# Will this change to a Trainium2 kernel pass its check?

The kernel runs 3 model parts in a row (sana, mpt1b, qwenmoe) on the 8 cores of one Trainium2 chip. It is written with Tile and Bass and kept as a source tree under src/, which a build step joins into one file. The check builds it, runs it in the instruction-level simulator with the race detector on, and compares the outputs with a reference. The source before the change passes.

## The change

~~~diff
--- a/src/common/stream.py
+++ b/src/common/stream.py
@@ -8,6 +8,7 @@
 class Stream:
     def __init__(self, kn):
         self.kn, self.tc, self.nc, self.turn = kn, kn.tc, kn.nc, 0
+        self.waiting = []
         self.ring = [kn.tc.alloc_semaphore(f"stream{i}") for i in range(RING)]
     def load(self, pieces, queue=None):
         queue = queue or self.nc.sync
@@ -21,8 +22,15 @@
                 for sem, (_, loads) in zip(sems, group):
                     for dst, src in loads:
                         queue.dma_start(out=dst, in_=src, **cut(src)).then_inc(sem, 16)
-    def hold(self, event):
-        hold(self.kn, self.nc.sync, event, "loads keep clear of the exchange")
+    def hold(self, *event):
+        hold(self.kn, self.nc.sync, self.kn[("event", *event)], "loads keep clear of the exchange")
+    def later(self, pieces):
+        self.waiting += pieces
+    def drip(self, *event, count=1):
+        now, self.waiting = self.waiting[:count], self.waiting[count:]
+        if now:
+            self.hold(*event)
+            self.load(now)
 class Weights:
     def __init__(self, kn, name, cuts, columns):
         self.cuts, self.tiles = list(zip(cuts, cuts[1:])), []
--- a/src/mpt1b/qkv.py
+++ b/src/mpt1b/qkv.py
@@ -5,12 +5,17 @@
 def prepare(kn):
     kn.keep("m_v", [P, SLOTS, COLS], BF16)
     kn.keep("m_kt", [P, HEADS, SLOTS * P], BF16)
-def project(kn, s):
+def begin(kn, s):
     accs = [kn.psum("acc", [P, COLS], F32) for _ in range(3)]
-    r = kn["m_rstd", ("x3", s)][:]
-    weights = [[kn[f"mpt1b_{n}"][k] for k in range(KT)] for n in "qkv"]
-    kn.kept["event", "m_qkv", s] = accumulate(kn, [kn["g1"][:, s, k, :] for k in range(KT)], [(a[:], w) for a, w in zip(accs, weights)])
-    qk = kn.tile("m_qk", [P, 2 * COLS], BF16)
+    multiply(kn, s, accs, range(KT // 2))
+    return accs
+def multiply(kn, s, accs, ks):
+    weights = [[kn[f"mpt1b_{n}"][k] for k in ks] for n in "qkv"]
+    outs = [(a[:], w) for a, w in zip(accs, weights)]
+    return accumulate(kn, [kn["g1"][:, s, k, :] for k in ks], outs, first=ks[0] == 0, last=ks[-1] == KT - 1)
+def finish(kn, s, accs):
+    kn.kept["event", "m_qkv", s] = multiply(kn, s, accs, range(KT // 2, KT))
+    r, qk = kn["m_rstd", ("x3", s)][:], kn.tile("m_qk", [P, 2 * COLS], BF16)
     kn.nc.vector.tensor_scalar(out=qk[:, 0:COLS], in0=accs[0][:], scalar1=r, scalar2=SCALE, op0=ALU.mult, op1=ALU.mult)
     kn.evac.scale(qk[:, COLS:], accs[1][:], r, "act")
     kn.evac.scale(kn["m_v"][:, s, :], accs[2][:], r, "act")
--- a/src/sana/down.py
+++ b/src/sana/down.py
@@ -6,7 +6,7 @@
     kn.keep("x3", [P, 4, COLS], BF16)
     kn.nc.gpsimd.memset(kn["g0"][96:P, :, HID_KT - 1, :], 1.0)
 def down(kn, s):
-    acc = project(kn, kn["g0"], kn["sana_wdown"], s, [HID_P] * (HID_KT - 1) + [HID_P + 1])
+    acc = project(kn, "down", kn["g0"], kn["sana_wdown"], s, [HID_P] * (HID_KT - 1) + [HID_P + 1])
     x3 = kn["x3"][:, s, :]
     kn.nc.vector.tensor_tensor(out=x3, in0=kn["res"][:, s, :], in1=acc[:], op=ALU.add)
     if s < 3:
--- a/src/sana/ln1.py
+++ b/src/sana/ln1.py
@@ -26,13 +26,13 @@
     return xn
 def turn(kn, chunk, slots, xs, engines):
     nc, vec, dst = kn.nc, kn["ln1_vec"], kn["g1"]
-    ps = kn.psum("tp", [P, len(chunk), 2, P], BF16)
+    ps = kn.psum("tp", [P, len(chunk), len(slots), P], BF16)
     for k in chunk:
         n = min(P, D - k * P)
         for j, xn in enumerate(xs):
             nc.tensor.transpose(out=ps[0:n, k - chunk[0], j, :], in_=xn[:, k * P : k * P + n], identity=kn.const.ident[:])
     for i, k in enumerate(chunk):
         n = min(P, D - k * P)
-        at = dst[0:n, slots[0] : slots[0] + 2, k, :]
+        at = dst[0:n, slots[0] : slots[-1] + 1, k, :]
         kn.evac.affine(at, ps[0:n, i, :, :], vec[0:n, k : k + 1], vec[0:n, KT + k : KT + k + 1], engines[i % len(engines)])
 
--- a/src/sana/loads.py
+++ b/src/sana/loads.py
@@ -1,7 +1,7 @@
 from src.common import split
-from src.common.base import CORES, P
+from src.common.base import P
 from src.common.stream import Weights
-from src.sana.config import COLS, D, FIRST, HID_KT, HID_P, HW, KT, RUNS, TWICE, head_cols
+from src.sana.config import COLS, D, FIRST, HID_KT, HID_P, HW, KT, RUNS, head_cols
 PARTS = ((slice(0, split.MAIN), split.main_cols), (slice(split.MAIN, COLS), split.tail_cols))
 def heads(kn, names, cuts):
     cols, out = head_cols(kn.pid), []
@@ -31,21 +31,12 @@
             if j == HID_KT:
                 yield t[HID_P : HID_P + 1, j - i - 1, at], b[cols].unsqueeze(0)
     return Weights(kn, "sana_wdown", cuts, COLS).pieces(loads)
-def output(kn):
+def output(kn, cuts=(0, 8, KT)):
     w = kn.ins["sana_w_o"]
-    weights = Weights(kn, "sana_wo", (0, 16, KT), COLS)
-    body, end = weights.tiles
-    for r in TWICE:
-        kn.nc.gpsimd.memset(end[16 * r : 16 * r + 16, :, :], 0.0)
     def loads(i, j, t):
         for at, of in PARTS:
-            cols = of(kn.pid)
-            for a, b in RUNS if j < KT else ():
-                src = w[FIRST[a] : FIRST[a] + HW * (b - a), cols].rearrange("(r i) n -> i r n", i=HW)
-                for c in range(2):
-                    yield t[:, 2 * a + c : 2 * b : 2, at], src[c * P : (c + 1) * P]
-            for r in range(CORES) if j == KT else ():
-                if r not in TWICE:
-                    yield t[16 * r : 16 * r + 16, :, at], w[FIRST[r] + 256 : FIRST[r] + HW, cols].rearrange("(p a) n -> p a n", a=2)
-    return weights.pieces(loads)
+            for a, b in RUNS:
+                src = w[FIRST[a] : FIRST[a] + HW * (b - a), of(kn.pid)].rearrange("(p k) n -> p k n", k=KT)
+                yield t[16 * a : 16 * b, :, at], src[:, i:j, :]
+    return Weights(kn, "sana_wo", cuts, COLS).pieces(loads)
 
--- a/src/sana/mix.py
+++ b/src/sana/mix.py
@@ -1,6 +1,8 @@
-from src.common.base import ALU, F32, P
+import concourse.bass as bass
+from src.common.base import ALU, CORES, F32, P
 from src.common.columns import send, turn
-from src.sana.config import DEN_EPS, E, HEADS, HW
+from src.common.stream import piece
+from src.sana.config import DEN_EPS, E, HEADS, HW, TWICE
 def mix(kn, s, qt):
     nc = kn.nc
     ps = kn.psum("aux", [P, HW + 16], F32)
@@ -12,11 +14,19 @@
     inv = kn.tile("den", [P, HEADS], F32)
     nc.vector.tensor_scalar(out=inv[:], in0=den, scalar1=DEN_EPS, scalar2=None, op0=ALU.add)
     nc.vector.reciprocal(out=inv[:], in_=inv[:])
+    nc.vector.tensor_tensor(out=inv[:, HEADS - 1 :], in0=inv[:, HEADS - 1 :], in1=kn["keep_last"][:], op=ALU.mult)
     out = kn["rows"].next()
     num = ps[:, 0:HW].rearrange("p (h e) -> p h e", e=E)
     by = inv[:].unsqueeze(2).to_broadcast([P, HEADS, E])
     nc.vector.tensor_tensor(out=out[:, 0:HW].rearrange("p (h e) -> p h e", e=E), in0=num, in1=by, op=ALU.mult)
     return out
 def send_mix(kn, s, rows):
-    send(kn, ("mix", s), kn["g0"][:, s], turn(kn, rows, "cols", 3, "act"), tail=E)
+    send(kn, ("mix", s), kn["g0"][:, s], turn(kn, rows[:, 0:HW], "cols", 3, "act", ways=3), spread=16)
+def prepare(kn):
+    nc, by_core = kn.nc, kn.tile("by_core", [P, CORES], F32)
+    nc.gpsimd.memset(by_core[:], 1.0)
+    for r in TWICE:
+        nc.gpsimd.memset(by_core[:, r : r + 1], 0.0)
+    keep = kn.keep("keep_last", [P, 1], F32)
+    kn.stream.load([piece(keep, (keep[:], by_core[:, bass.ds(kn.pid, 1)]))])
 
--- a/src/sana/oproj.py
+++ b/src/sana/oproj.py
@@ -14,7 +14,7 @@
     res = kn.keep("res", [P, 4, COLS], F32)
     kn.nc.gpsimd.tensor_tensor(out=res[:], in0=kn["x_own"][:], in1=kn["b_o"][:].unsqueeze(1).to_broadcast([P, 4, COLS]), op=ALU.add)
 def project_out(kn, s):
-    acc = project(kn, kn["g0"], kn["sana_wo"], s, [P] * KT)
+    acc = project(kn, "o", kn["g0"], kn["sana_wo"], s, [P] * KT)
     x2 = kn["res"][:, s, :]
     kn.nc.vector.tensor_tensor(out=x2, in0=x2, in1=acc[:], op=ALU.add)
     norm.send_stats(kn, ("x2", s), x2)
--- a/src/sana/plan.py
+++ b/src/sana/plan.py
@@ -7,6 +7,6 @@
     "sana_qt": ("b", 5120, 2), "state": ("b", 6656, 1), "key_sum": ("b", 7424, 1), "den": ("b", 7456, 2), "scaled": ("b", 7520, 1),
     "xn": ("c", 0, 2), "res": ("c", 0, 1), "x3": ("c", 4480, 1),
     "rows0": ("c", 6720, 1), "rows1": ("c", 7488, 1), "rows2": ("c", 8256, 1), "rows3": ("c", 9024, 1), "rows4": ("c", 9792, 1),
-    "sana_g_m": ("d", 0, 1), "sana_b_m": ("d", 576, 1), "x_own": ("kt", 0, 1), "b_o": ("kt", 2240, 1),
+    "by_core": ("b", 8640, 1), "keep_last": ("b", 8672, 1), "sana_g_m": ("d", 0, 1), "sana_b_m": ("d", 576, 1), "x_own": ("kt", 0, 1), "b_o": ("kt", 2240, 1),
 }
 
--- a/src/sana/project.py
+++ b/src/sana/project.py
@@ -1,8 +1,8 @@
 from src.common.base import F32, P
 from src.common.matmul import accumulate
 from src.sana.config import COLS
-def project(kn, buf, w, s, rows):
+def project(kn, name, buf, w, s, rows):
     acc = kn.psum("acc", [P, COLS], F32)
-    accumulate(kn, [buf[0:n, s, k, :] for k, n in enumerate(rows)], [(acc[:], [w[k][0:n] for k, n in enumerate(rows)])])
+    kn.kept["event", name, s] = accumulate(kn, [buf[0:n, s, k, :] for k, n in enumerate(rows)], [(acc[:], [w[k][0:n] for k, n in enumerate(rows)])])
     return acc
 
--- a/src/sana/qkv.py
+++ b/src/sana/qkv.py
@@ -15,12 +15,12 @@
     return [kn["g1"][0 : k_rows(k), s, k, :] for k in ks]
 def weights(kn, name, ks):
     return [kn[f"sana_w{name}"][k][0 : k_rows(k)] for k in ks]
-def keys_values(kn, slots, xs, engines, between=()):
+def keys_values(kn, slots, turns, between=()):
     accs = [[kn.psum("acc", [P, HW], F32) for _ in range(2)] for _ in slots]
-    ln1.turn(kn, ln1.CHUNKS[0], slots, xs, ("act", "dve"))
     for i, ks in enumerate(ln1.CHUNKS):
-        if i + 1 < len(ln1.CHUNKS):
-            ln1.turn(kn, ln1.CHUNKS[i + 1], slots, xs, engines)
+        for c in (0, 1) if i == 0 else (i + 1,):
+            for one, xs, engines in turns if c < len(ln1.CHUNKS) else ():
+                ln1.turn(kn, ln1.CHUNKS[c], one, xs, engines)
         for s, (pk, pv) in zip(slots, accs):
             outs = [(pk[:], weights(kn, "k", ks)), (pv[:], weights(kn, "v", ks))]
             accumulate(kn, operands(kn, s, ks), outs, first=i == 0, last=ks[-1] == KT - 1)
@@ -31,7 +31,7 @@
         kn.evac.copy(kn["sana_v"][:, s, :], pv[:], "dve")
 def queries(kn, s):
     pq, ks = kn.psum("acc", [P, HW], F32), range(KT)
-    accumulate(kn, operands(kn, s, ks), [(pq[:], weights(kn, "q", ks))])
+    kn.kept["event", "q", s] = accumulate(kn, operands(kn, s, ks), [(pq[:], weights(kn, "q", ks))])
     q = kn["rows"].next()
     kn.evac.relu(q[:, 0:HW], pq[:], "act")
     return q
--- a/src/sana/up.py
+++ b/src/sana/up.py
@@ -22,7 +22,7 @@
 def send_normal(kn, s, h):
     send(kn, ("h2", s), kn["g1"][:, s], turn(kn, h, "cols", 3, "act", ways=2), tail=TAIL, spread=16)
 def up(kn, s):
-    acc = project(kn, kn["g1"], kn["sana_wup"], s, [P] * 16 + [96, 97])
+    acc = project(kn, "up", kn["g1"], kn["sana_wup"], s, [P] * 16 + [96, 97])
     h = kn["rows"].next()
     kn.nc.scalar.activation(out=h[:, 0:COLS], in_=acc[:], func=ACTF.Gelu_apprx_tanh)
     return h
--- a/src/schedule.py
+++ b/src/schedule.py
@@ -13,26 +13,29 @@
 from src.sana import down, ln1, loads, mix, oproj, qkv, state, up
 def head(kn):
     load = kn.stream.load
-    load([ln1.load(kn, 0), ln1.vector_loads(kn), ln1.load(kn, 1), ln1.load(kn, 2), ln1.load(kn, 3)], kn.nc.scalar)
+    load([ln1.load(kn, 0), ln1.vector_loads(kn), ln1.load(kn, 1)], kn.nc.scalar)
     load(loads.heads(kn, "kv", (0, 4, 8, 12, 17)))
+    load([ln1.load(kn, 2), ln1.load(kn, 3)])
     load(loads.heads(kn, "q", (0, 8, 17)))
     xs = [ln1.normal(kn, s) for s in range(2)]
     vectors.turn(kn, "ln1_vec", kn["vec_rows"])
     for prepare in (ln1.bias_rows, qkv.prepare):
         prepare(kn)
     later = []
-    qkv.keys_values(kn, (0, 1), xs, ("act",), [lambda: later.append(ln1.normal(kn, 2)), lambda: later.append(ln1.normal(kn, 3))])
+    between = [lambda: later.append(ln1.normal(kn, 2)), lambda: later.append(ln1.normal(kn, 3))]
+    qkv.keys_values(kn, (0, 1), [((0,), xs[:1], ("act", "dve")), ((1,), xs[1:], ("act",))], between)
     load(oproj.residual_loads(kn))
     load(loads.output(kn))
     load(up.vector_loads(kn))
     load(loads.up(kn))
-    for prepare in (state.prepare, down.prepare, keys.prepare, attend.prepare, kn.const.attention):
+    load(loads.down(kn))
+    for prepare in (state.prepare, mix.prepare, down.prepare, keys.prepare, attend.prepare, kn.const.attention):
         prepare(kn)
-    load(loads.down(kn))
     load(norms.gain_loads(kn) + attend.slope_loads(kn))
-    load(mpt_loads.qkv(kn))
-    qkv.keys_values(kn, (2, 3), later, ("act", "dve"))
+    qkv.keys_values(kn, (2, 3), [((2, 3), later, ("act", "dve"))])
 def sana(kn):
+    drip = kn.stream.drip
+    kn.stream.later(mpt_loads.qkv(kn))
     qs, mixes = {}, {}
     qkv.prepare_rows(kn)
     oproj.residual(kn)
@@ -47,55 +50,59 @@
     mix.send_mix(kn, 2, mixes[2])
     mixes[3] = mix.mix(kn, 3, qkv.turn_queries(kn, qs[3]))
     mix.send_mix(kn, 3, mixes[3])
-    oproj.project_out(kn, 0)
-    oproj.project_out(kn, 1)
-    oproj.project_out(kn, 2)
+    for s in range(3):
+        oproj.project_out(kn, s)
+    drip("o", 1)
     up.send_normal(kn, 0, up.second_norm(kn, 0))
     oproj.project_out(kn, 3)
-    up.send_normal(kn, 1, up.second_norm(kn, 1))
-    up.send_normal(kn, 2, up.second_norm(kn, 2))
-    up.send_normal(kn, 3, up.second_norm(kn, 3))
+    drip("o", 3)
+    for s in range(1, 4):
+        up.send_normal(kn, s, up.second_norm(kn, s))
     hs = {0: up.up(kn, 0)}
     for s in range(1, 4):
         hs[s] = up.up(kn, s)
         up.send_hidden(kn, s - 1, hs[s - 1])
+    drip("up", 1)
     up.send_hidden(kn, 3, hs[3])
-    down.down(kn, 0)
-    down.down(kn, 1)
-    down.down(kn, 2)
+    drip("up", 3)
+    for s in range(3):
+        down.down(kn, s)
+    drip("down", 1)
     norms.send_normal(kn, "h1", 0, norms.first(kn, 0))
     down.down(kn, 3)
+    drip("down", 3)
     norms.send_normal(kn, "h1", 1, norms.first(kn, 1))
     norms.send_normal(kn, "h1", 2, norms.first(kn, 2))
 def mpt1b(kn):
     mpt_qkv.prepare(kn)
     mpt_oproj.prepare(kn)
-    qk, ps = {}, {}
-    qk[0] = mpt_qkv.project(kn, 0)
+    accs, ps = {0: mpt_qkv.begin(kn, 0)}, {}
+    qk = {0: mpt_qkv.finish(kn, 0, accs[0])}
     attend.slope_rows(kn)
-    kn.stream.hold(kn["event", "m_qkv", 0])
+    kn.stream.hold("m_qkv", 0)
     kn.stream.load(mpt_loads.output(kn))
     kn.stream.load(mpt_loads.up(kn))
     for s in range(3):
         if s < 2:
-            qk[s + 1] = mpt_qkv.project(kn, s + 1)
+            accs[s + 1] = mpt_qkv.begin(kn, s + 1)
         mpt_qkv.turn_qk(kn, s, qk[s])
         ps[s] = [attend.scores(kn, s, h) for h in range(2)]
-        if s:
-            attend.send_mix(kn, s - 1, ps[s - 1])
+        if s < 2:
+            qk[s + 1] = mpt_qkv.finish(kn, s + 1, accs[s + 1])
+            attend.send_mix(kn, s, ps[s])
+    mpt_oproj.project(kn, 0)
     attend.send_mix(kn, 2, ps[2])
-    for s in range(3):
+    kn.stream.later(mpt_loads.down(kn))
+    kn.stream.drip("m_o", 0, count=2)
+    for s in range(1, 3):
         mpt_oproj.project(kn, s)
+    kn.stream.drip("m_o", 2, count=2)
     for s in range(3):
         norms.send_normal(kn, "m_h2", s, norms.second(kn, s))
     hs = {0: mpt_mlp.up(kn, 0)}
-    kn.stream.hold(kn["event", "m_up", 0])
-    kn.stream.load(mpt_loads.down(kn))
+    kn.stream.drip("m_up", 0, count=4)
     kn.stream.load(keys.load(kn, i) for i in range(4))
     hs[1] = mpt_mlp.up(kn, 1)
-    for s in range(4):
-        down.send_rows(kn, s)
-        down.store(kn, s)
     mpt_mlp.turn_hidden(kn, 0, hs[0])
     mpt_mlp.down(kn, 0)
     for i, engine in enumerate(("act", "dve", "act", "dve")):
@@ -103,9 +110,12 @@
     kn.stream.load(keys.load(kn, i) for i in range(4, 8))
     kn.stream.load(q_loads.small(kn))
     kn.stream.load(q_loads.qkv(kn))
-    kn.stream.load(q_loads.values(kn))
     mpt_mlp.turn_hidden(kn, 1, hs[1])
     mpt_mlp.down(kn, 1)
+    for s in range(4):
+        down.send_rows(kn, s)
+        down.store(kn, s)
+    kn.stream.load(q_loads.values(kn))
     out.reduce(kn, 0)
     q_norm.send_normal(kn)
     hs[2] = mpt_mlp.up(kn, 2)
~~~

## Review

The diff adds tiles by_core and keep_last to src/sana/plan.py at ("b", 8640) and ("b", 8672), and rewires sends in src/sana/mix.py. The diff shows no sizes of the neighbours. This look reads src/sana/plan.py: which tiles lie in areas b and c, and at which offsets?

~~~text
$ cat -n src/sana/plan.py | sed -n '1,20p'
1	W = 280 * 18 * 2
2	QKV = 288 * 18 * 2
3	PLACES = {
4	    "sana_wk": ("r1", 0, 1), "sana_wv": ("r1", QKV, 1), "sana_wq": ("r1", 2 * QKV, 1),
5	    "sana_wo": ("r2", 0, 1), "sana_wup": ("r2", W, 1), "sana_wdown": ("r2", 2 * W, 1),
6	    "sana_k": ("b", 0, 1), "sana_v": ("b", 2304, 1), "cols": ("b", 0, 5),
7	    "sana_qt": ("b", 5120, 2), "state": ("b", 6656, 1), "key_sum": ("b", 7424, 1), "den": ("b", 7456, 2), "scaled": ("b", 7520, 1),
8	    "xn": ("c", 0, 2), "res": ("c", 0, 1), "x3": ("c", 4480, 1),
9	    "rows0": ("c", 6720, 1), "rows1": ("c", 7488, 1), "rows2": ("c", 8256, 1), "rows3": ("c", 9024, 1), "rows4": ("c", 9792, 1),
10	    "sana_g_m": ("d", 0, 1), "sana_b_m": ("d", 576, 1), "x_own": ("kt", 0, 1), "b_o": ("kt", 2240, 1),
11	}
~~~

Line 7 shows area b with den at 7456, scaled at 7520, so by_core at 8640 sits after scaled; line 8 puts xn and res in area c at 0 and x3 at 4480. Area sizes are not shown. This look greps PLACES, the name of the table in that file: which file gives each area its size?

~~~text
$ grep -rnE 'PLACES|AREAS|"b":|"c":|"kt":|SIZES|def (psum|tile|keep|place)\b' src
src/mpt1b/plan.py:2:PLACES = {
src/main.py:19:        kn = Kernel(tc, ins, outs, Arena(tc, stack, memory.REGIONS, memory.PLACES, memory.BANKS))
src/qwenmoe/plan.py:2:PLACES = {
src/sana/plan.py:3:PLACES = {
src/common/arena.py:12:    def tile(self, name, shape, dtype, part=None, at=0):
src/common/arena.py:19:    def psum(self, tag, shape, dtype):
src/common/kernel.py:11:    def keep(self, name, shape, dtype, slot=None):
src/memory.py:1:from src.mpt1b.plan import PLACES as MPT1B
src/memory.py:2:from src.qwenmoe.plan import PLACES as QWENMOE
src/memory.py:3:from src.sana.plan import PLACES as SANA
src/memory.py:8:    "kt": 16384,
src/memory.py:16:    "b": 11264,
src/memory.py:17:    "c": 10560,
src/memory.py:27:PLACES = COMMON | SANA | MPT1B | QWENMOE
src/build.py:181:    def place(name):
~~~

The last result shows area b is 11264 bytes and area c 10560 at src/memory.py lines 16 and 17, with PSUM tags passed as memory.BANKS in src/main.py line 19. This look reads src/memory.py whole: how many PSUM buffers have tags acc, tp and aux?

~~~text
$ cat -n src/memory.py | sed -n '1,50p'
1	from src.mpt1b.plan import PLACES as MPT1B
2	from src.qwenmoe.plan import PLACES as QWENMOE
3	from src.sana.plan import PLACES as SANA
4	REGIONS = {
5	    "g0": 20480,
6	    "g1": 20480,
7	    "x": 17920,
8	    "kt": 16384,
9	    "st": 2624,
10	    "r1": 32768,
11	    "r2": 32768,
12	    "r3": 24576,
13	    "r4": 8192,
14	    "con": 3712,
15	    "a": 8192,
16	    "b": 11264,
17	    "c": 10560,
18	    "d": 2688,
19	}
20	COMMON = {
21	    "g0": ("g0", 0, 1), "g1": ("g1", 0, 1), "x": ("x", 0, 1), "stats": ("st", 0, 1),
22	    "ident": ("con", 0, 1), "block": ("con", 256, 1), "causal": ("con", 512, 1),
23	    "vec_rows": ("con", 768, 1), "ln1_vec": ("con", 1024, 1), "ln_stats": ("con", 1184, 2),
24	    "sum16": ("con", 1440, 1), "odd16": ("con", 1472, 1), "ones": ("con", 1504, 1), "half": ("con", 1536, 1),
25	    "stat_out": ("con", 1568, 6), "mean_var": ("con", 1760, 4), "rstd": ("con", 1888, 2),
26	}
27	PLACES = COMMON | SANA | MPT1B | QWENMOE
28	BANKS = {"acc": (0, 4), "tp": (4, 2), "aux": (6, 2)}
~~~

Line 28 of src/memory.py gives acc 4 banks, tp 2 and aux 2, and line 8 of src/sana/plan.py gives xn 2 buffers. The diff calls ln1.normal for slots 2 and 3 in between while slots 0 and 1 are turned separately. This look reads src/sana/ln1.py: what does normal allocate, and does turn read xn after a later normal?

~~~text
$ cat -n src/sana/ln1.py | sed -n '1,45p'
1	from src.common import norm, vectors
2	from src.common.base import ALU, BF16, F32, P
3	from src.common.stream import piece
4	from src.sana.config import D, EPS, KT, SLOTS
5	PARTS, PART = 5, 448
6	CHUNKS = tuple(range(k, min(k + 4, KT)) for k in range(0, KT, 4))
7	def load(kn, s):
8	    t = kn["x", s]
9	    return piece(t, (t[:], kn.ins["sana_x"][SLOTS[s] : SLOTS[s] + P, :]))
10	def vector_loads(kn):
11	    def rows(v):
12	        return [v[0 : 17 * P].rearrange("(k p) -> k p", p=P), v[17 * P : D]]
13	    return vectors.loads(kn, "vec_rows", rows(kn.ins["sana_g_a"]) + rows(kn.ins["sana_b_a"]))
14	def bias_rows(kn):
15	    for p in (64, 96):
16	        kn.nc.gpsimd.memset(kn["g1"][p : p + 1, :, KT - 1, :], 1.0)
17	def normal(kn, s):
18	    nc, x = kn.nc, kn["x", s]
19	    st = kn.tile("ln_stats", [P, PARTS, 6], F32)
20	    for i in range(PARTS):
21	        nc.vector.bn_stats(out=st[:, i, :], in_=x[:, i * PART : (i + 1) * PART])
22	    mv, r = norm.moments(kn, st[:].rearrange("p a b -> p (a b)")), kn.tile("rstd", [P, 1], F32)
23	    norm.rstd(kn, r[:], mv[:, 1:2], EPS)
24	    xn = kn.tile("xn", [P, D], BF16)
25	    nc.vector.tensor_scalar(out=xn[:], in0=x[:], scalar1=mv[:, 0:1], scalar2=r[:], op0=ALU.subtract, op1=ALU.mult)
26	    return xn
27	def turn(kn, chunk, slots, xs, engines):
28	    nc, vec, dst = kn.nc, kn["ln1_vec"], kn["g1"]
29	    ps = kn.psum("tp", [P, len(chunk), 2, P], BF16)
30	    for k in chunk:
31	        n = min(P, D - k * P)
32	        for j, xn in enumerate(xs):
33	            nc.tensor.transpose(out=ps[0:n, k - chunk[0], j, :], in_=xn[:, k * P : k * P + n], identity=kn.const.ident[:])
34	    for i, k in enumerate(chunk):
35	        n = min(P, D - k * P)
36	        at = dst[0:n, slots[0] : slots[0] + 2, k, :]
37	        kn.evac.affine(at, ps[0:n, i, :, :], vec[0:n, k : k + 1], vec[0:n, KT + k : KT + k + 1], engines[i % len(engines)])
~~~

The readers of xn and the places of normal depend on the loop of keys_values that the diff rewrites, and the lines printed so far do not show where between is called. This look reads src/sana/qkv.py: at which step does between run?

~~~text
$ cat -n src/sana/qkv.py | sed -n '1,60p'
1	from src.common.base import BF16, F32, P
2	from src.common.columns import turn
3	from src.common.matmul import accumulate
4	from src.common.rows import Padded
5	from src.sana import ln1
6	from src.sana.config import COLS, HW, KT
7	def prepare(kn):
8	    kn.keep("sana_k", [P, 4, HW], BF16)
9	    kn.keep("sana_v", [P, 4, HW], BF16)
10	def prepare_rows(kn):
11	    kn.kept["rows"] = Padded(kn, "rows", COLS, 5)
12	def k_rows(k):
13	    return P if k < KT - 1 else 65
14	def operands(kn, s, ks):
15	    return [kn["g1"][0 : k_rows(k), s, k, :] for k in ks]
16	def weights(kn, name, ks):
17	    return [kn[f"sana_w{name}"][k][0 : k_rows(k)] for k in ks]
18	def keys_values(kn, slots, xs, engines, between=()):
19	    accs = [[kn.psum("acc", [P, HW], F32) for _ in range(2)] for _ in slots]
20	    ln1.turn(kn, ln1.CHUNKS[0], slots, xs, ("act", "dve"))
21	    for i, ks in enumerate(ln1.CHUNKS):
22	        if i + 1 < len(ln1.CHUNKS):
23	            ln1.turn(kn, ln1.CHUNKS[i + 1], slots, xs, engines)
24	        for s, (pk, pv) in zip(slots, accs):
25	            outs = [(pk[:], weights(kn, "k", ks)), (pv[:], weights(kn, "v", ks))]
26	            accumulate(kn, operands(kn, s, ks), outs, first=i == 0, last=ks[-1] == KT - 1)
27	        for step in between[i : i + 1]:
28	            step()
29	    for s, (pk, pv) in zip(slots, accs):
30	        kn.evac.relu(kn["sana_k"][:, s, :], pk[:], "act")
31	        kn.evac.copy(kn["sana_v"][:, s, :], pv[:], "dve")
32	def queries(kn, s):
33	    pq, ks = kn.psum("acc", [P, HW], F32), range(KT)
34	    accumulate(kn, operands(kn, s, ks), [(pq[:], weights(kn, "q", ks))])
35	    q = kn["rows"].next()
36	    kn.evac.relu(q[:, 0:HW], pq[:], "act")
37	    return q
38	def turn_queries(kn, q):
39	    return turn(kn, q, "sana_qt", 3, "dve")
~~~

Line 27 calls between after step i, so ln1.normal(2) is issued at i=0 while turns of chunks 2 to 4 of xs[0] follow. Hazards named: a DVE wait ahead of DVE evacuations of tp, acc banks held across begin and finish, by_core overlap, drip waits, sana_wo row order. This look reads src/common/arena.py: when does a rotated xn buffer or tp bank come free?

~~~text
$ cat -n src/common/arena.py | sed -n '1,50p'
1	import concourse.bass as bass
2	from src.common.base import width
3	BANK = 2048
4	class Arena:
5	    def __init__(self, tc, stack, regions, places, banks):
6	        self.start, at = {}, 0
7	        for name, size in regions.items():
8	            self.start[name], at = (at, size), at + size
9	        self.places, self.banks = places, banks
10	        self.sbuf = stack.enter_context(tc.sbuf_pool(name="arena", bufs=1))
11	        self.bank = stack.enter_context(tc.tile_pool(name="banks", bufs=1, space=bass.MemoryType.PSUM))
12	    def tile(self, name, shape, dtype, part=None, at=0):
13	        region, offset, bufs = self.places[name]
14	        start, size = self.start[region]
15	        slot = -(-width(shape, dtype) // 32) * 32
16	        assert offset + at + bufs * slot <= size, f"{name}: {offset + at} + {bufs} x {slot} bytes in {region} of {size}"
17	        tag = name if part is None else f"{name}_{part}"
18	        return self.sbuf.tile(shape, dtype, name=tag, tag=tag, bufs=bufs, offset=start + offset + at)
19	    def psum(self, tag, shape, dtype):
20	        first, bufs = self.banks[tag]
21	        assert width(shape, dtype) <= BANK, f"{tag}: {shape} is more than a bank"
22	        return self.bank.tile(shape, dtype, name=tag, tag=tag, bufs=bufs, offset=first * BANK)
~~~

Line 18 of src/common/arena.py makes xn a tagged tile of 2 rotating buffers and line 22 does the same for tp banks; when they are freed those lines did not show. The diff gives slot 0 the engines act and dve. This look asks which engine affine uses for each name, from the class behind kn.evac.

~~~text
$ grep -rnE 'class Evac|def affine|def relu|def copy|def scale|tensor_scalar\(out=out|"dve"|psum\("acc"|Fake|Order|priority' src/common
src/common/norm.py:14:    kn.nc.vector.tensor_scalar(out=out, in0=var, scalar1=eps, scalar2=None, op0=ALU.add)
src/common/evac.py:3:class Evac:
src/common/evac.py:5:        self.nc, self.busy = nc, {"act": 0.0, "dve": 0.0}
src/common/evac.py:7:        cost = {"act": ACT_NS[0] + n * ACT_NS[1], "dve": DVE_NS[0] + n * DVE_NS[1]}
src/common/evac.py:11:    def copy(self, out, in_, engine=None):
src/common/evac.py:15:    def relu(self, out, in_, engine=None):
src/common/evac.py:18:        return self.nc.vector.tensor_scalar(out=out, in0=in_, scalar1=0.0, scalar2=None, op0=ALU.max)
src/common/evac.py:19:    def scale(self, out, in_, by, engine=None):
src/common/evac.py:22:        return self.nc.vector.tensor_scalar(out=out, in0=in_, scalar1=by, scalar2=None, op0=ALU.mult)
src/common/evac.py:23:    def affine(self, out, in_, by, plus, engine=None):
src/common/evac.py:26:        return self.nc.vector.tensor_scalar(out=out, in0=in_, scalar1=by, scalar2=plus, op0=ALU.mult, op1=ALU.add)
src/common/softmax.py:9:    nc.vector.tensor_scalar(out=out, in0=out, scalar1=total[:], scalar2=None, op0=ALU.mult)
~~~

The freeing rule for a rotated tag is still open from src/common/arena.py, as it lies with tc.tile_pool and tc.sbuf_pool in the library. This look greps docs for release, rotation and program order: which page says when a pool slot is freed and whether the scheduler keeps each engine in issue order?

~~~text
$ grep -rnE 'releas|rotat|program order|in-order|in order|reorder|priority|deadlock' docs
(library or docs, not printed)
~~~

The evac grep showed the names act and dve at lines 5 and 7 and nc.vector at lines 18, 22 and 26 of src/common/evac.py, and docs/trainium-docs/programming-models/02-tile.md line 110 says the default scheduler picks the ready instruction of best priority, unless changed. This look asks whether src sets its own order, where hold is, where acc, tp and aux are taken, and what signature turn and send have.

~~~text
$ grep -rnE 'manual_schedule|schedul|TileContext|def hold|def turn\(|def send\(|psum\("|def accumulate|"m_o"|"m_up"|"m_qkv"|TWICE|FIRST =|RUNS =' src
src/mpt1b/mlp.py:7:    halves = [kn.psum("acc", [P, HALF], F32) for _ in range(2)]
src/mpt1b/mlp.py:11:        kn.kept["event", "m_up", s] = accumulate(kn, lhs, [(a[:], [w[k][:, i * HALF : (i + 1) * HALF] for k in range(KT)])])
src/mpt1b/mlp.py:25:        acc = kn.psum("acc", [P, HALF], F32)
src/mpt1b/attend.py:20:    sc = kn.psum("aux", [P, n], F32)
src/mpt1b/attend.py:35:    acc = kn.psum("acc", [P, HEADS, P], F32)
src/mpt1b/qkv.py:9:    accs = [kn.psum("acc", [P, COLS], F32) for _ in range(3)]
src/mpt1b/qkv.py:12:    kn.kept["event", "m_qkv", s] = accumulate(kn, [kn["g1"][:, s, k, :] for k in range(KT)], [(a[:], w) for a, w in zip(accs, weights)])
src/mpt1b/out.py:6:    acc, got = kn.psum("aux", [P, COLS], F32), received(kn, s)
src/mpt1b/oproj.py:8:    acc = kn.psum("acc", [P, COLS], F32)
src/mpt1b/oproj.py:10:    kn.kept["event", "m_o", s] = accumulate(kn, [kn["g0"][:, s, k, :] for k in range(KT)], [(acc[:], [w[k] for k in range(KT)])])
src/main.py:2:from src import memory, schedule
src/main.py:29:        schedule.run(kn)
src/qwenmoe/attend.py:10:    sc, qm = kn.psum("aux", [SEQS, HEADS, PAST], F32), scratch.view(kn, "masked")
src/qwenmoe/attend.py:34:    pe, ps = kn.nc.tensor, kn.psum("tp", [P, 2 * HEADS, SEQS], BF16)
src/qwenmoe/attend.py:40:    acc, cache = kn.psum("aux", [P, HEADS, SEQS], F32), kn["values"]
src/qwenmoe/qkv.py:6:    accs = [kn.psum("acc", [SEQS, COLS], F32) for _ in range(3)]
src/qwenmoe/qkv.py:24:    ps = kn.psum("tp", [P, HEADS, SEQS], BF16)
src/qwenmoe/oproj.py:10:        acc = kn.psum("acc", [SEQS, CHUNK], F32)
src/qwenmoe/oproj.py:21:        acc, at = kn.psum("acc", [SEQS, CHUNK], F32), slice(c, c + CHUNK)
src/qwenmoe/keys.py:12:def turn(kn, i, engine):
src/qwenmoe/keys.py:13:    raw, ps = kn["k_raw", i], kn.psum("tp", [P, STEP, P], BF16)
src/sana/mix.py:6:    ps = kn.psum("aux", [P, HW + 16], F32)
src/sana/config.py:8:FIRST = [r * 35 // 4 * E for r in range(8)]
src/sana/config.py:9:RUNS = ((0, 1), (1, 5), (5, 8))
src/sana/config.py:11:TWICE = (0, 4)
src/sana/project.py:5:    acc = kn.psum("acc", [P, COLS], F32)
src/sana/state.py:8:    ps = kn.psum("aux", [P, 3, 132], F32)
src/sana/loads.py:4:from src.sana.config import COLS, D, FIRST, HID_KT, HID_P, HW, KT, RUNS, TWICE, head_cols
src/sana/loads.py:38:    for r in TWICE:
src/sana/loads.py:48:                if r not in TWICE:
src/sana/qkv.py:19:    accs = [[kn.psum("acc", [P, HW], F32) for _ in range(2)] for _ in slots]
src/sana/qkv.py:33:    pq, ks = kn.psum("acc", [P, HW], F32), range(KT)
src/sana/ln1.py:27:def turn(kn, chunk, slots, xs, engines):
src/sana/ln1.py:29:    ps = kn.psum("tp", [P, len(chunk), 2, P], BF16)
src/schedule.py:76:    kn.stream.hold(kn["event", "m_qkv", 0])
src/schedule.py:92:    kn.stream.hold(kn["event", "m_up", 0])
src/schedule.py:136:    with kn.tc.manual_schedule():
src/common/transpose.py:4:    ps = kn.psum("tp", [width, n, rows], BF16)
src/common/stream.py:24:    def hold(self, event):
src/common/order.py:3:def hold(kn, engine, event, reason):
(46 lines in all)
~~~

The grep answered: src sets its own order with manual_schedule at src/schedule.py line 136, acc, tp and aux are listed, hold is in src/common/order.py; of turn the printed lines hold only the definitions in src/sana/ln1.py and src/qwenmoe/keys.py, of send none. This look reads src/schedule.py from line 75: does that block enclose head, so that ln1.normal(2) stays ahead of later DVE evacuations?

~~~text
$ cat -n src/schedule.py | sed -n '75,150p'
75	    attend.slope_rows(kn)
76	    kn.stream.hold(kn["event", "m_qkv", 0])
77	    kn.stream.load(mpt_loads.output(kn))
78	    kn.stream.load(mpt_loads.up(kn))
79	    for s in range(3):
80	        if s < 2:
81	            qk[s + 1] = mpt_qkv.project(kn, s + 1)
82	        mpt_qkv.turn_qk(kn, s, qk[s])
83	        ps[s] = [attend.scores(kn, s, h) for h in range(2)]
84	        if s:
85	            attend.send_mix(kn, s - 1, ps[s - 1])
86	    attend.send_mix(kn, 2, ps[2])
87	    for s in range(3):
88	        mpt_oproj.project(kn, s)
89	    for s in range(3):
90	        norms.send_normal(kn, "m_h2", s, norms.second(kn, s))
91	    hs = {0: mpt_mlp.up(kn, 0)}
92	    kn.stream.hold(kn["event", "m_up", 0])
93	    kn.stream.load(mpt_loads.down(kn))
94	    kn.stream.load(keys.load(kn, i) for i in range(4))
95	    hs[1] = mpt_mlp.up(kn, 1)
96	    for s in range(4):
97	        down.send_rows(kn, s)
98	        down.store(kn, s)
99	    mpt_mlp.turn_hidden(kn, 0, hs[0])
100	    mpt_mlp.down(kn, 0)
101	    for i, engine in enumerate(("act", "dve", "act", "dve")):
102	        keys.turn(kn, i, engine)
103	    kn.stream.load(keys.load(kn, i) for i in range(4, 8))
104	    kn.stream.load(q_loads.small(kn))
105	    kn.stream.load(q_loads.qkv(kn))
106	    kn.stream.load(q_loads.values(kn))
107	    mpt_mlp.turn_hidden(kn, 1, hs[1])
108	    mpt_mlp.down(kn, 1)
109	    out.reduce(kn, 0)
110	    q_norm.send_normal(kn)
111	    hs[2] = mpt_mlp.up(kn, 2)
112	    return hs[2]
113	def last(kn, hidden):
114	    q_qkv.project(kn)
115	    kn.stream.load(q_loads.output(kn))
116	    mpt_mlp.turn_hidden(kn, 2, hidden)
117	    q_qkv.rotate(kn)
118	    q_attend.new_score(kn)
119	    mpt_mlp.down(kn, 2)
120	    for i, engine in enumerate(("act", "dve", "act", "dve")):
121	        keys.turn(kn, 4 + i, engine)
122	    q_qkv.masked(kn)
123	    out.reduce(kn, 1)
124	    for s in range(2):
125	        out.send_rows(kn, s)
126	    scores = q_attend.scores(kn)
127	    q_attend.softmax(kn, scores)
128	    out.reduce(kn, 2)
129	    out.send_rows(kn, 2)
130	    q_attend.values(kn)
131	    q_oproj.project(kn)
132	    for s in range(3):
133	        out.store(kn, s)
134	    q_oproj.finish(kn)
135	def run(kn):
136	    with kn.tc.manual_schedule():
137	        head(kn)
138	        sana(kn)
139	        last(kn, mpt1b(kn))
140	        kn.ex.settle()
~~~

The freeing rule of a rotated slot under manual_schedule is still open; the earlier docs grep pointed to docs/trainium-docs/programming-models/02-tile.md at line 110 on the order of the scheduler. This look reads lines 100 to 135 there: does manual_schedule keep the traced order per engine, and what becomes of a cycle of waits?

~~~text
$ cat -n docs/trainium-docs/programming-models/02-tile.md | sed -n '100,135p'
(library or docs, not printed)
~~~

Lines 136 to 139 of src/schedule.py run head inside manual_schedule, and line 110 of the Tile page says how the default scheduler picks and points, among others, to a manual section. This look greps that page for manual and slot: are engines kept in traced order, and may a slot wait be met by an instruction traced later?

~~~text
$ grep -rnE '[Mm]anual.schedule|manual_schedule|traced order|trace order|slot|never waits|cycle' docs/trainium-docs/programming-models/02-tile.md
(library or docs, not printed)
~~~

Line 184 of the Tile page says a manual region without an engine list keeps every engine in written order, and line 206 that a slot freed only later on the same engine stops the build with a deadlock. Open hazards left unread are wo rows, by_core, drip, columns and acc banks held from begin to finish. What does the check give for the changed kernel?

## Verdict

1. The change splits ln1.turn per slot in head; slot 0 now evacuates tp with act and dve in each chunk. Previously only CHUNKS[0] used dve for slots 0 and 1; later chunks used act alone (src/sana/qkv.py:20-23 and the diff).
2. xn has two buffers (src/sana/plan.py:8). ln1.normal(2), run after step i=0 (qkv.py:27), takes a third xn and writes it with nc.vector (ln1.py:24-25). Later turns still transpose xs[0] and xs[1], up to the last chunk. By 02-tile.md:48, as xn is placed by offset, that first write waits until the xn tile written earlier on its bytes has had its last use.
3. run puts head inside manual_schedule() (src/schedule.py:136-137), which by 02-tile.md:184 keeps every engine in written order.
4. Before, DVE could stand in that wait, as act alone emptied tp for the rest.
5. Now chunk 2 of slot 0 has DVE evacuations written after normal(2). They stand behind its write. PE needs them: tp has two banks (src/memory.py:28), so chunk 3 of slot 0 needs chunk 2's bank, and chunk 2's matmuls read g1 ahead of the last transposes. The last transposes free xn. DVE waits for PE and PE for DVE: a cycle.
6. Still open, weighed lower: the sana_wo row order with spread=16, the by_core and keep_last bytes from b 8640, drip's holds, and acc banks held from begin to finish (four banks, three held). The cycle comes first.

Forecast: deadlock.

## The check

~~~text
tile_stack_sana_mpt1b_qwenmoe.py: 48 modules, 1216 lines
E   concourse.bass_interp.DeadlockException: Deadlock detected!
E   Tile xn_292 (needed by I-293, InstTensorScalarPtr from src/sana/ln1.py:25) is waiting for a slot of tag 'xn' (without tag= or offset=, a tile's tag is its name) of pool 'arena' (bufs=2); all of that tag's slots are held by xn_202, xn_215.
E   Tile tp_341 (needed by I-342, InstMatmult from src/sana/ln1.py:33) is waiting for a slot of tag 'tp' (without tag= or offset=, a tile's tag is its name) of pool 'banks' (bufs=2); all of that tag's slots are held by tp_294, tp_303.
E   If the tiles on a line above must be live at the same time, raise bufs= for their tag or give some of them another tag.
E   If tiles on the same bytes must be live at the same time, give one of them other bytes, for example with offset= or a larger ring window.
Core 0 deadlocked waiting for tile slot xn_292 (space=SB, bytes=573440, tag=Some("xn_arena_95")) in I-293
Core 0 deadlocked waiting for tile slot tp_341 (space=PSUM, bytes=262144, tag=Some("tp_banks_98")) in I-342
(cores stuck: [0]; every core's waits and its program are in check.log)
1 failed
~~~

## Finding the cause

The check gave a deadlock: xn_292 of src/sana/ln1.py line 25 waits for slots held by xn_202 and xn_215, and tp_341 of line 33 waits for tp_294 and tp_303. This look greps check.log for those names and ln1.py: which instruction holds tp_294, and on which engine?

~~~text
$ grep -rnE 'tp_294|tp_303|xn_202|I-293|I-30[0-9]|ln1\.py' check.log
3:Core 0, ins I-300, InstTensorScalarPtr from src/common/evac.py:26 deadlocked waiting for instruction I-293, InstTensorScalarPtr from src/sana/ln1.py:25 to start in instruction I-300
4:Core 0, ins I-301, InstActivation from src/common/evac.py:25 deadlocked waiting for instruction I-300, InstTensorScalarPtr from src/common/evac.py:26 to complete in instruction I-301
5:Core 0, ins I-302, InstTensorScalarPtr from src/common/evac.py:26 deadlocked waiting for instruction I-301, InstActivation from src/common/evac.py:25 to complete in instruction I-302
6:Core 0, ins I-302, InstTensorScalarPtr from src/common/evac.py:26 deadlocked waiting for instruction I-300, InstTensorScalarPtr from src/common/evac.py:26 to start in instruction I-302
7:Core 0, ins I-308, InstActivation from src/common/evac.py:25 deadlocked waiting for instruction I-301, InstActivation from src/common/evac.py:25 to start in instruction I-308
8:Core 0, ins I-309, InstActivation from src/common/evac.py:25 deadlocked waiting for instruction I-308, InstActivation from src/common/evac.py:25 to start in instruction I-309
9:Core 0, ins I-310, InstActivation from src/common/evac.py:25 deadlocked waiting for instruction I-309, InstActivation from src/common/evac.py:25 to start in instruction I-310
10:Core 0, ins I-310, InstActivation from src/common/evac.py:25 deadlocked waiting for instruction I-308, InstActivation from src/common/evac.py:25 to start in instruction I-310
11:Core 0, ins I-311, InstActivation from src/common/evac.py:25 deadlocked waiting for instruction I-309, InstActivation from src/common/evac.py:25 to start in instruction I-311
12:Core 0, ins I-311, InstActivation from src/common/evac.py:25 deadlocked waiting for instruction I-308, InstActivation from src/common/evac.py:25 to start in instruction I-311
14:Core 0, ins I-329, InstBNStats from src/sana/ln1.py:21 deadlocked waiting for instruction I-302, InstTensorScalarPtr from src/common/evac.py:26 to start in instruction I-329
15:Core 0, ins I-330, InstBNStats from src/sana/ln1.py:21 deadlocked waiting for instruction I-329, InstBNStats from src/sana/ln1.py:21 to start in instruction I-330
16:Core 0, ins I-331, InstBNStats from src/sana/ln1.py:21 deadlocked waiting for instruction I-330, InstBNStats from src/sana/ln1.py:21 to start in instruction I-331
17:Core 0, ins I-332, InstBNStats from src/sana/ln1.py:21 deadlocked waiting for instruction I-331, InstBNStats from src/sana/ln1.py:21 to start in instruction I-332
18:Core 0, ins I-333, InstBNStats from src/sana/ln1.py:21 deadlocked waiting for instruction I-332, InstBNStats from src/sana/ln1.py:21 to start in instruction I-333
19:Core 0, ins I-335, InstBNStatsAggregate from src/common/norm.py:11 deadlocked waiting for instruction I-331, InstBNStats from src/sana/ln1.py:21 to complete in instruction I-335
[cut]
~~~

The new loop of keys_values decides which engines each chunk gets. This look reads src/sana/qkv.py from line 14 in its changed form: on which line does the engines tuple reach ln1.turn?

~~~text
$ cat -n src/sana/qkv.py | sed -n '14,40p'
14	def operands(kn, s, ks):
15	    return [kn["g1"][0 : k_rows(k), s, k, :] for k in ks]
16	def weights(kn, name, ks):
17	    return [kn[f"sana_w{name}"][k][0 : k_rows(k)] for k in ks]
18	def keys_values(kn, slots, turns, between=()):
19	    accs = [[kn.psum("acc", [P, HW], F32) for _ in range(2)] for _ in slots]
20	    for i, ks in enumerate(ln1.CHUNKS):
21	        for c in (0, 1) if i == 0 else (i + 1,):
22	            for one, xs, engines in turns if c < len(ln1.CHUNKS) else ():
23	                ln1.turn(kn, ln1.CHUNKS[c], one, xs, engines)
24	        for s, (pk, pv) in zip(slots, accs):
25	            outs = [(pk[:], weights(kn, "k", ks)), (pv[:], weights(kn, "v", ks))]
26	            accumulate(kn, operands(kn, s, ks), outs, first=i == 0, last=ks[-1] == KT - 1)
27	        for step in between[i : i + 1]:
28	            step()
29	    for s, (pk, pv) in zip(slots, accs):
30	        kn.evac.relu(kn["sana_k"][:, s, :], pk[:], "act")
31	        kn.evac.copy(kn["sana_v"][:, s, :], pv[:], "dve")
32	def queries(kn, s):
33	    pq, ks = kn.psum("acc", [P, HW], F32), range(KT)
34	    kn.kept["event", "q", s] = accumulate(kn, operands(kn, s, ks), [(pq[:], weights(kn, "q", ks))])
35	    q = kn["rows"].next()
36	    kn.evac.relu(q[:, 0:HW], pq[:], "act")
37	    return q
38	def turn_queries(kn, q):
39	    return turn(kn, q, "sana_qt", 3, "dve")
~~~

The meaning of the engine names act and dve in affine was read only in part earlier, with nc.vector at line 26 of src/common/evac.py. This look reads that file: does the name dve send an affine evacuation to nc.vector and the name act to nc.scalar, without a choice by load?

~~~text
$ cat -n src/common/evac.py | sed -n '1,30p'
1	from src.common.base import ACTF, ALU
2	ACT_NS, DVE_NS = (200.0, 0.72), (90.0, 1.05)
3	class Evac:
4	    def __init__(self, nc):
5	        self.nc, self.busy = nc, {"act": 0.0, "dve": 0.0}
6	    def pick(self, n, engine=None):
7	        cost = {"act": ACT_NS[0] + n * ACT_NS[1], "dve": DVE_NS[0] + n * DVE_NS[1]}
8	        e = engine or min(cost, key=lambda x: self.busy[x] + cost[x])
9	        self.busy[e] += cost[e]
10	        return e
11	    def copy(self, out, in_, engine=None):
12	        if self.pick(out.free_size(), engine) == "act":
13	            return self.nc.scalar.copy(out=out, in_=in_)
14	        return self.nc.vector.tensor_copy(out=out, in_=in_)
15	    def relu(self, out, in_, engine=None):
16	        if self.pick(out.free_size(), engine) == "act":
17	            return self.nc.scalar.activation(out=out, in_=in_, func=ACTF.Relu)
18	        return self.nc.vector.tensor_scalar(out=out, in0=in_, scalar1=0.0, scalar2=None, op0=ALU.max)
19	    def scale(self, out, in_, by, engine=None):
20	        if self.pick(out.free_size(), engine) == "act":
21	            return self.nc.scalar.activation(out=out, in_=in_, func=ACTF.Copy if isinstance(by, float) else ACTF.Identity, scale=by)
22	        return self.nc.vector.tensor_scalar(out=out, in0=in_, scalar1=by, scalar2=None, op0=ALU.mult)
23	    def affine(self, out, in_, by, plus, engine=None):
24	        if self.pick(out.free_size(), engine) == "act":
25	            return self.nc.scalar.activation(out=out, in_=in_, func=ACTF.Identity, scale=by, bias=plus)
26	        return self.nc.vector.tensor_scalar(out=out, in0=in_, scalar1=by, scalar2=plus, op0=ALU.mult, op1=ALU.add)
~~~

Lines 24 to 26 of src/common/evac.py send the name act to nc.scalar and the name dve to nc.vector, line 23 of src/sana/qkv.py passes the tuple on, and check.log line 3 has DVE I-300 behind I-293; the lines did not say what holds tp_294. Does the check pass with slot 0's chunks after between on act?

The message names xn_292, written by I-293 at src/sana/ln1.py:25, waiting for slots held by xn_202 and xn_215. The tag has two buffers. The change gave slot 0 the engines act and dve for every chunk in head. At step 0 of keys_values between runs ln1.normal(2), whose write on DVE waits until xn is last transposed, in the last chunk. At step 1 chunk 2 of slot 0 has evacuations on DVE (evac.py:26, I-300 and I-302); the manual schedule keeps them behind I-293: in check.log I-300 waits for I-293 to start (line 3) and I-302 for I-300 (line 6). tp has two banks and is not emptied, so the transposes of tp_341 wait, and xn is never freed. For slots 0 and 1 the old code passed only act after chunk 0. The line is the ("act", "dve") of slot 0 in src/schedule.py.

~~~diff
--- a/src/sana/qkv.py
+++ b/src/sana/qkv.py
@@ -20,7 +20,7 @@
     for i, ks in enumerate(ln1.CHUNKS):
         for c in (0, 1) if i == 0 else (i + 1,):
             for one, xs, engines in turns if c < len(ln1.CHUNKS) else ():
-                ln1.turn(kn, ln1.CHUNKS[c], one, xs, engines)
+                ln1.turn(kn, ln1.CHUNKS[c], one, xs, engines[:1] if i and between else engines)
         for s, (pk, pv) in zip(slots, accs):
             outs = [(pk[:], weights(kn, "k", ks)), (pv[:], weights(kn, "v", ks))]
             accumulate(kn, operands(kn, s, ks), outs, first=i == 0, last=ks[-1] == KT - 1)
~~~

The build likely passes ln1.py, as DVE has no evacuation behind normal(2) that frees xn, and chunks 0 and 1 of slot 0 keep dve. The whole check likely passes; among the open points are the row order of sana_wo with spread=16 and the holds of drip, which were not read.

~~~text
tile_stack_sana_mpt1b_qwenmoe.py: 48 modules, 1216 lines
Relative error of output 0 in the simulator: 2.700e-03
Relative error of output 1 in the simulator: 4.009e-03
Relative error of output 2 in the simulator: 4.916e-03
1 passed
~~~

## Why

In head's first keys_values call, ln1.normal(2) writes a third xn on DVE after step 0, while later chunks still transpose the first two; xn has two buffers (src/sana/plan.py:8). The change gave slot 0 act and dve in every chunk. Under manual_schedule, DVE's evacuations of chunk 2 (I-300, I-302) stood behind that write (I-293), which waited for transposes needing those evacuations; the build stopped at xn_292 and tp_341. With slot 0's chunks after step 0 on act alone the check passed, which bears this out; the runs do not separate the tp wait from that of chunk 2's matmuls for g1. In these runs this call held with act alone evacuating the chunks turned after normal(2), and failed with dve among slot 0's.

Read before the verdict: src/sana/plan.py:1-20, src/memory.py:1-50, src/sana/ln1.py:1-45, src/sana/qkv.py:1-60, src/common/arena.py:1-50, src/schedule.py:75-150, docs/trainium-docs/programming-models/02-tile.md:100-135.
